# Will this change to a Trainium2 kernel pass its check?

The kernel runs 3 model parts in a row (gpt2xl, stablelm, starcoder3) on the 8 cores of one Trainium2 chip. It is written with Tile and Bass and kept as a source tree under src/, which a build step joins into one file. The check builds it, runs it in the instruction-level simulator with the race detector on, and compares the outputs with a reference. The source before the change passes.

## The change

~~~diff
--- a/src/gpt2xl/up.py
+++ b/src/gpt2xl/up.py
@@ -27,7 +27,7 @@
                 marks[f] = m.pe.tick(inst)
                 s.last(m.pe, bank.f32, m.wup if f < 6 else m.wup6)
             s.last(m.pe, *(m.h2T[0:1 + (ks[0] > 0)] if half else m.h2T[2:]))
-            if after_first and ks[0]:
+            if after_first:
                 after_first(marks[group[0]])
                 after_first = None
         for f in group:
--- a/src/schedule.py
+++ b/src/schedule.py
@@ -59,21 +59,22 @@
     exchanges.gather_h2(m, x, 0)
     with section(m, "project0") as s:
         mark = project.multiply(m, s, 0, 1, m.bank[2:4])
-        ready = norm2.centre(m, s, 0, mark)
+        keys3.turn(m, s, m.bank[4:8], range(3))
     exchanges.gather_h2(m, x, 1)
     with section(m, "keys") as s:
-        norm2.with_bias(m, s)
-        keys3.turn(m, s, m.bank[0:4], range(5))
-        norm2.turn(m, s, 0, m.bank[6:8], *ready)
-        keys3.turn(m, s, m.bank[0:4], range(5, 9))
+        keys3.turn(m, s, m.bank[4:8], range(3, 9))
+    with section(m, "up1a") as s:
+        ready = norm2.centre(m, s, 0, mark)
+        norm2.with_bias(m, s, *ready)
+        def loads_of_the_next(mark):
+            norm2.turn(m, s, 0, m.bank[4:6], *ready)
+            weights(m, s, [(m.wd2, "stablelm_w_down")], mark)
+            hidden2.up_weights(m, s)
+            down2.load_selectors(m, s)
+        up.run(m, s, 1, m.bank[0:4], ((0, 1, 2, 3),), loads_of_the_next)
     exchanges.gather_h2(m, x, 2)
-def gpt2xl_up(m):
-    def loads_of_the_next(mark):
-        weights(m, s, [(m.wd2, "stablelm_w_down")], mark)
-        hidden2.up_weights(m, s)
-        down2.load_selectors(m, s)
-    with section(m, "up1") as s:
-        up.run(m, s, 1, m.bank[0:4], ((0, 1, 2, 3), (4, 5, 6)), loads_of_the_next)
+    with section(m, "up1b") as s:
+        up.run(m, s, 1, m.bank[0:4], ((4, 5, 6),))
 def block(m, x, b, banks, before=None):
     with section(m, f"down{b}") as s:
         if before:
@@ -111,7 +112,8 @@
         second(s)
     enter3.gather_parts(m, x, 1)
     block(m, x, 3, low, lambda s: (enter3.selectors(m, s), down2.select(m, s, m.hid2, slice(64, 192))))
-    block(m, x, 4, high)
+    block(m, x, 4, high, lambda s: m.sp.wait(m.pe.tick(m.nc.tensor.matmul(m.bank[7].f32[:, 0:1], m.ident, m.zeros[:, 0:1], start=True, stop=True))))
+    exchanges.store_y0(m, 0)
     block(m, x, 5, low)
     m.todo.add(hidden2.units(m, m.bank[5:8]) + down2.units(m, (m.bank[7], m.bank[5], m.bank[6])))
 def starcoder3_enter(m, x):
@@ -140,7 +142,6 @@
         weights(m, s, [(m.wo3, "starcoder3_w_o")])
         m.todo.fill(s, 9)
         m.todo.flush(s)
-    exchanges.store_y0(m, 0)
     exchanges.store_y0(m, 1)
     down2.scatter_b(m, x, 0)
     with section(m, "rotary3") as s:
@@ -187,7 +188,6 @@
         constants3.gains(m, s, m.bank[5])
     phase(m, 4, [m.mixown, m.K24, m.V24], gpt2xl_attention)
     phase(m, 3, m.h2T, gpt2xl_middle)
-    gpt2xl_up(m)
     phase(m, 5, [*m.recv[0:2], m.h1A, m.h1B, m.y0all[0]], gpt2xl_down)
     phase(m, 15, [*m.recv[2:6], m.p16, m.p8, m.q72, m.kn, m.vn, m.mixall, m.recvA, m.recvB, m.y0all[1], m.y1all, m.y2],
           ahead, lambda m, x: starcoder3_attend(m, x, *starcoder3_enter(m, x)), starcoder3_leave)
~~~

## Review

The diff moves gpt2xl_up into gpt2xl_middle in src/schedule.py and shifts keys3.turn to banks 4 to 7. This look reads the schedule around the first hunk: which sections, banks and gathers stand before and after the moved calls?

~~~text
$ cat -n src/schedule.py | sed -n '28,100p'
28	    consts.pick(m, scratch[:, 0:128].rearrange("p (r a) -> p r a", r=8))
29	    constants3.pick8(m, scratch[:, 128:192].rearrange("p (r a) -> p r a", r=8))
30	    constants3.make(m)
31	    pads.first(m)
32	def gpt2xl_attention(m, x):
33	    head24.gather(m, x)
34	    state = ({}, {}, {})
35	    attention.run_a(m, state)
36	    exchanges.scatter_mix(m, x, 0)
37	    attention.run_b(m, state)
38	    exchanges.scatter_mix(m, x, 1)
39	    with section(m, "own") as s:
40	        project.residual(m, s)
41	        constants3.signed_sine(m, s)
42	    with section(m, "b_down") as s:
43	        loads.bias_down(m, s)
44	    with section(m, "head24") as s:
45	        head24.attend(m, s, m.bank[0:5])
46	def gpt2xl_middle(m, x):
47	    with section(m, "project1") as s:
48	        pad = norm2.pad(m, s)
49	        one = project.turned(m, s, 1, m.bank[0:2])
50	        keys3.load(m, s, m.Kn, "k_past", m.pe.mark())
51	        hidden2.gate_weights(m, s)
52	        pads.repeated(m, s)
53	        project.multiply(m, s, 1, 0, m.bank[2:4], *one)
54	        zero = project.turned(m, s, 0, m.bank[6:8])
55	        mark = project.multiply(m, s, 1, 1, m.bank[4:6])
56	        ready = norm2.centre(m, s, 1, mark)
57	        project.multiply(m, s, 0, 0, m.bank[0:2], *zero)
58	        norm2.turn(m, s, 1, m.bank[6:8], *ready, pad)
59	    exchanges.gather_h2(m, x, 0)
60	    with section(m, "project0") as s:
61	        mark = project.multiply(m, s, 0, 1, m.bank[2:4])
62	        ready = norm2.centre(m, s, 0, mark)
63	    exchanges.gather_h2(m, x, 1)
64	    with section(m, "keys") as s:
65	        norm2.with_bias(m, s)
66	        keys3.turn(m, s, m.bank[0:4], range(5))
67	        norm2.turn(m, s, 0, m.bank[6:8], *ready)
68	        keys3.turn(m, s, m.bank[0:4], range(5, 9))
69	    exchanges.gather_h2(m, x, 2)
70	def gpt2xl_up(m):
71	    def loads_of_the_next(mark):
72	        weights(m, s, [(m.wd2, "stablelm_w_down")], mark)
73	        hidden2.up_weights(m, s)
74	        down2.load_selectors(m, s)
75	    with section(m, "up1") as s:
76	        up.run(m, s, 1, m.bank[0:4], ((0, 1, 2, 3), (4, 5, 6)), loads_of_the_next)
77	def block(m, x, b, banks, before=None):
78	    with section(m, f"down{b}") as s:
79	        if before:
80	            before(s)
81	        down.run(m, s, b, banks)
82	    exchanges.scatter_part(m, x, b)
83	def gpt2xl_down(m, x):
84	    low, high = m.bank[0:4], m.bank[4:8]
85	    block(m, x, 0, high)
86	    block(m, x, 1, low)
87	    with section(m, "up0") as s:
88	        up.run(m, s, 0, high, [(f,) for f in range(3)])
89	        mark = finish.run(m, s, (0, 1), low, c2.STATS, enter2.statistics(m, s))
90	        centred = enter2.centre(m, s, mark)
91	        down2.residual(m, s, centred[0])
92	        down2.select(m, s, m.hidA, slice(0, 64))
93	        up.run(m, s, 0, high, [(f,) for f in range(3, 6)])
94	        enter2.turn(m, s, centred, low[0])
95	        up.run(m, s, 0, high, [(6,)])
96	    enter2.gather_a(m, x)
97	    with section(m, "part_b") as s:
98	        enter2.choose(m, s)
99	    enter2.gather_b(m, x)
100	    exchanges.send_y0(m, x, 0)
~~~

Before the change norm2.with_bias and norm2.turn ran in section keys, ahead of gather_h2 index 2; afterwards norm2.centre, with_bias and turn sit inside up1a, with turn called from after_first. This look follows the norm2 names: what do centre, with_bias and turn read, write and wait for, and what arguments do they take?

~~~text
$ cat -n src/gpt2xl/norm2.py | sed -n '1,75p'
1	from concourse import mybir
2	from src.common import flip, norm
3	from src.gpt2xl import config as c
4	from src.gpt2xl.norm1 import columns
5	ALU = mybir.AluOpType
6	CUT = 900
7	def pad(m, s):
8	    m.pool.settle()
9	    for t in m.h2own:
10	        mark = m.pool.tick(m.nc.gpsimd.memset(t[64:128, 12, :], 0.0))
11	    s.last(m.pool, *m.h2own)
12	    return mark
13	def centre(m, s, half, mark):
14	    rows = c.HALVES[half]
15	    st, mv, out, x = (t[rows] for t in (m.st[half], m.mv[half], m.xhat2, m.xres))
16	    root, mark = norm.scales(m, s, mv, c.EPS, norm.aggregate(m, s, st, mv, 4, mark))
17	    return [norm.centred(m, s, line, out[:, a:b], x[:, a:b], mv, one) for line, a, b, one in ((m.dve, 0, CUT, root), (m.act, CUT, c.D, mark))]
18	def turn(m, s, half, banks, *ready):
19	    gains, biases = columns(m, 30, 43)
20	    ps = flip.transposes(m, s, m.xhat2[c.HALVES[half]], [(128 * k, c.krows(k)) for k in range(c.KT)], banks, 7, *ready)
21	    flip.scaled(m, s, ps, lambda k: m.h2own[half][0:c.krows(k), k, :], gains, biases)
22	def with_bias(m, s, *read):
23	    m.pool.settle()
24	    m.pool.wait(*read)
25	    mark = m.pool.tick(m.nc.gpsimd.tensor_tensor(m.xres, m.xres, m.rowd, ALU.add))
26	    s.last(m.pool, m.xres, m.rowd)
27	    return mark
~~~

norm2.py shows centre splitting the work over dve and act, with_bias adding rowd into xres on pool after waiting its arguments, and turn writing h2own[0] through transposes. The diff also changes the guard of after_first in up.py. When does after_first run, and which h2T tiles, banks and marks do the matmuls of half 1 use?

~~~text
$ cat -n src/gpt2xl/up.py | sed -n '1,60p'
1	from concourse import mybir
2	from src.gpt2xl import config as c
3	ACT = mybir.ActivationFunctionType
4	def tokens(m, half, k):
5	    if not half:
6	        return m.h2T[2][:, :, k, :]
7	    return m.h2T[0][:, :, k, :] if k < c.CUT else m.h2T[1][:, :, k - c.CUT, :]
8	def leave(m, s, half, f, bank, read):
9	    m.act.wait(read)
10	    hid = m.hid[half][:, f, :] if f < 6 else m.hid6[half]
11	    dst = hid.rearrange("p (b o a) -> p o b a", b=3, o=8)
12	    src = bank.f32[:, 0:c.HALF].rearrange("p (o b a) -> p o b a", o=8, b=3)
13	    mark = m.act.tick(m.nc.scalar.activation(dst, src, ACT.Gelu_apprx_tanh, bias=m.cols1[:, 56 + f:57 + f]))
14	    bank.freed = (mark,)
15	    s.last(m.act, bank.f32, hid, m.cols1)
16	def run(m, s, half, banks, groups, after_first=None):
17	    for group in groups:
18	        marks = {}
19	        for ks in (range(c.CUT), range(c.CUT, c.KT)):
20	            for f in group:
21	                bank = banks[f % len(banks)]
22	                w = m.wup[:, :, 128 * f:128 * f + 128] if f < 6 else m.wup6
23	                if not ks[0]:
24	                    m.pe.wait(*bank.freed)
25	                for k in ks:
26	                    inst = m.nc.tensor.matmul(bank.f32[:, 0:c.HALF], w[:, k, :], tokens(m, half, k), start=k == 0, stop=k == c.KT - 1)
27	                marks[f] = m.pe.tick(inst)
28	                s.last(m.pe, bank.f32, m.wup if f < 6 else m.wup6)
29	            s.last(m.pe, *(m.h2T[0:1 + (ks[0] > 0)] if half else m.h2T[2:]))
30	            if after_first and ks[0]:
31	                after_first(marks[group[0]])
32	                after_first = None
33	        for f in group:
34	            leave(m, s, half, f, banks[f % len(banks)], marks[f])
~~~

after_first now runs after the first k range of group one, so its mark is the tick of matmuls k below CUT of f 0, with the groups of banks 0 to 3 still open, and h2T[1] used afterwards. The diff brings up.run of half 1, which was called between two phases, into the phase of gpt2xl_middle. Where does the plan of gpt2xl place these tiles?

~~~text
$ cat -n src/gpt2xl/plan.py | sed -n '1,75p'
1	from src.common.arena import BF16, F32
2	from src.gpt2xl import config as c
3	def place(m):
4	    p = m.arena.place
5	    m.hT = [p(f"hT{h}", "D", h * 9984, [128, c.KT, c.HALF]) for h in range(2)]
6	    tiles = ((9984, c.CUT), (15360, c.KT - c.CUT), (0, c.KT))
7	    m.h2T = [p(f"h2T{i}", "D", at, [128, 8, n, 48]) for i, (at, n) in enumerate(tiles)]
8	    m.recv = [p(f"recv{b}", "D", at, [128, c.D]) for b, at in enumerate((9984, 13184, 0, 3200, 6400, 9600))]
9	    m.wqk = p("wqk", "E", 0, [128, c.KT, 384])
10	    m.wv = p("wv", "E", 9984, [128, c.KT, 192])
11	    m.w24 = p("w24", "E", 14976, [128, c.KT, 192])
12	    m.xt = [p(f"xt{b}", "A", 3200 * b, [128, c.D]) for b in range(c.BLOCKS)]
13	    m.xhat = [p(f"centred{i}", "F", 3072 + 3200 * i, [128, c.D]) for i in range(3)]
14	    m.PT = [p(f"PT{i}", "F", 7680 + 4608 * i, [128, 6, c.HALF]) for i in range(2)]
15	    m.mix = [p(f"mix{h}", "F", 16896 + 1536 * h, [128, 3, 192]) for h in range(2)]
16	    m.mixown = p("mixown", "F", 0, [c.ROWS, 8, 192])
17	    m.mixT = [p(f"mixT{h}", "F", 4096 + 1248 * h, [128, c.KT, 48]) for h in range(2)]
18	    m.xhat2 = p("xhat2", "F", 7680, [c.ROWS, c.D])
19	    m.h2own = [p(f"h2own{h}", "F", 10880 + 1248 * h, [128, c.KT, 48]) for h in range(2)]
20	    m.part = [p(f"part{i}", "F", 4736 + 3200 * i, [128, c.D]) for i in range(2)]
21	    m.QT = [p(f"QT{h}", "G", 2304 * h, [128, c.SLOTS, c.HALF]) for h in range(2)]
22	    m.KTr = [p(f"KTr{h}", "G", 4608 + 2304 * h, [128, c.SLOTS, c.HALF]) for h in range(2)]
23	    m.V = p("V", "G", 9216, [128, c.BLOCKS, c.SLOTS, 65])
24	    m.hid = [p(f"hid{h}", "G", 5376 * h, [128, 6, c.HALF]) for h in range(2)]
25	    m.hid6 = [p(f"hid6{h}", "G", 5376 * h + 4608, [128, c.HALF]) for h in range(2)]
26	    m.y0 = p("y0own", "G", 10752, [c.ROWS, c.D])
27	    m.xres = p("xres", "H", 0, [c.ROWS, c.D], F32)
28	    m.wo = p("wo", "A", 0, [128, c.KT, c.D])
29	    m.wup = p("wup", "B", 0, [128, c.KT, c.FF])
30	    m.wdn = p("wdn", "B", 21504, [128, 6, c.D])
31	    m.wdn6 = p("wdn6", "B", 40704, [128, 400])
32	    m.wup6 = p("wup6", "F", 13408, [128, c.KT, 128])
33	    m.rowd = p("rowd", "G", 10752, [c.ROWS, c.D])
34	    m.stage1 = p("stage1", "H", 0, [26, 128])
35	    m.stage1b = p("stage1b", "H", 256, [3, 128])
36	    m.stage1c = p("stage1c", "H", 512, [33, 128])
37	    m.st = [p(f"st{i}", "K", at, [128, 4, 6], F32) for i, at in enumerate((2304, 2112))]
38	    m.mv = [p(f"mv{i}", "K", at, [128, 4], F32) for i, at in enumerate((2400, 2208))]
39	    m.mx = [p(f"mx{i}", "K", at, [128, 3, 2], F32) for i, at in enumerate((1760, 1824))]
40	    m.negm = p("negm", "K", 2432, [128, c.SLOTS, c.BLOCKS])
41	    m.rinv = [p(f"rinv{i}", "K", at, [128, 3], F32) for i, at in enumerate((2496, 2240))]
42	    m.bv = p("bv", "K", 2528, [128, 192])
43	    last_head(m, p)
44	def last_head(m, p):
45	    n, at = c.ROWS, 0
46	    for name, shape, dtype in (
47	            ("xown", [n, c.D], BF16), ("rowb", [n, c.D], BF16),
48	            ("hTown", [128, c.KT, n], BF16), ("b24", [n, 192], BF16), ("qkv24", [n, 192], BF16), ("kT24", [64, n], BF16),
49	            ("table0", [n, 8 * n], F32), ("table1", [n, 8 * n], F32), *((f"bound{i}", [n, 1], F32) for i in range(4)),
50	            ("mask240", [n, 8 * n], BF16), ("mask241", [n, 8 * n], BF16),
51	            ("mix24", [n, 64], BF16),
52	            ("K24", [128, 8, n], BF16),
53	            ("V24", [n, 8, 65], BF16), ("qT24", [128, n], BF16), ("P24", [n, 8, n], BF16),
54	            ("negm24", [n, 1], BF16), ("mx24", [n, 2], F32), ("rinv24", [n, 1], F32)):
55	        if name == "mix24":
56	            at = max(at, 20480)
57	        size = 4 if dtype == F32 else 2
58	        for d in shape[1:]:
59	            size *= d
60	        setattr(m, name, p(name, "C", at, shape, dtype))
61	        at += (size + 31) // 32 * 32
62	    m.tables, m.masks24 = [m.table0, m.table1], [m.mask240, m.mask241]
63	    m.bounds = [m.bound0, m.bound1, m.bound2, m.bound3]
~~~

Beside the plan, the diff names tiles and helpers whose definitions decide several hazards. This look searches all of src/ for section, phase, weights, wd2, y0all, store_y0 and zeros, among others: where are they defined and used?

~~~text
$ grep -rnE 'def (section|phase|weights|store_y0|gather_h2|up_weights|load_selectors|gate_weights|with_bias|settle|last|freed|tick|wait)\b|\bwd2\b|y0all|m\.zeros|with_bias|store_y0' src
src/schedule.py:20:def weights(m, s, names, *after):
src/schedule.py:65:        norm2.with_bias(m, s)
src/schedule.py:72:        weights(m, s, [(m.wd2, "stablelm_w_down")], mark)
src/schedule.py:143:    exchanges.store_y0(m, 0)
src/schedule.py:144:    exchanges.store_y0(m, 1)
src/schedule.py:175:def phase(m, sems, outs, *stages):
src/schedule.py:191:    phase(m, 5, [*m.recv[0:2], m.h1A, m.h1B, m.y0all[0]], gpt2xl_down)
src/schedule.py:192:    phase(m, 15, [*m.recv[2:6], m.p16, m.p8, m.q72, m.kn, m.vn, m.mixall, m.recvA, m.recvB, m.y0all[1], m.y1all, m.y2],
src/common/warm.py:3:    rhs = m.zeros.unsqueeze(1).to_broadcast([128, 8, 64])
src/common/warm.py:7:    s.last(m.pe, m.ident, m.zeros, bank.f32)
src/common/lines.py:6:    def tick(self, inst):
src/common/lines.py:10:    def wait(self, *marks):
src/common/lines.py:18:    def settle(self):
src/common/lines.py:23:    def last(self, line, *tensors):
src/common/lines.py:35:def section(m, name):
src/common/tables.py:13:    m.zeros = p("zeros", "K", 1600, [128, 64])
src/common/tables.py:17:    m.y0all = [m.nc.dram_tensor(f"y0all{n}", [8, rows, 1600], BF16)[:, :, :] for n, rows in enumerate((32, 64))]
src/common/consts.py:14:    g.memset(m.zeros, 0.0)
src/gpt2xl/norm2.py:22:def with_bias(m, s, *read):
src/gpt2xl/exchanges.py:4:def gather_h2(m, x, n):
src/gpt2xl/exchanges.py:10:    x.to_rank0(m.y0all[n], *(((0, m.y0[96:112, :]), (16, m.y0[0:48, :])) if n else ((0, m.y0[64:96, :]),)))
src/gpt2xl/exchanges.py:11:def store_y0(m, n):
src/gpt2xl/exchanges.py:13:        m.nc.sync.dma_start(m.outs[0][128 * b:128 * b + 128, :].rearrange("(r a) n -> r a n", r=8), m.y0all[n][:, 16 * i:16 * i + 16, :],
src/stablelm/down.py:10:def load_selectors(m, s):
src/stablelm/down.py:21:    m.pool.tick(m.nc.gpsimd.tensor_copy(m.wd2[OWN, 5, 0:c.DIN], m.y0[OWN, :]))
src/stablelm/down.py:22:    m.pool.tick(m.nc.gpsimd.tensor_copy(m.wd2[OWN, 5, c.DIN:c.D], m.y0[OWN, 0:c.D - c.DIN]))
src/stablelm/down.py:23:    s.last(m.pool, m.wd2, m.y0)
src/stablelm/down.py:31:    pairs = [(m.hid2[0:c.drows(f), f, :], m.wd2[0:c.drows(f), f, a:a + 512]) for f in range(c.FT)]
src/stablelm/plan.py:8:    m.wd2 = p("wd2", "A", 0, [128, c.FT, c.D])
src/stablelm/ahead.py:35:    chains = [[(m.hidA[0:c.drows(f), f, :], m.wd2[0:c.drows(f), f, a:a + 512]) for f in range(c.FT)] for a in (1024 * n, 1024 * n + 512)]
src/stablelm/hidden.py:8:def gate_weights(m, s):
src/stablelm/hidden.py:10:def up_weights(m, s):
~~~

The plans of gpt2xl and stablelm place wo and wd2 at region A offset 0; that of gpt2xl places rowd and y0own at G 10752, wup6 at F 13408 just past h2own[1]'s end, and xres at H. schedule.py:175 defines phase and store_y0 stands at 143. Where do the blocks of down and the store of y0all[0] stand?

~~~text
$ cat -n src/schedule.py | sed -n '96,175p'
96	    enter2.gather_a(m, x)
97	    with section(m, "part_b") as s:
98	        enter2.choose(m, s)
99	    enter2.gather_b(m, x)
100	    exchanges.send_y0(m, x, 0)
101	def ahead(m, x):
102	    low, high = m.bank[0:4], m.bank[4:8]
103	    block(m, x, 2, high)
104	    with section(m, "ahead") as s:
105	        ready = ahead2.hidden(m, s, m.bank[0:3], lambda mark: project3.load(m, s, mark))
106	        first = ahead2.down(m, s, 0, (m.bank[3], m.bank[4]), ready)
107	        second = ahead2.down(m, s, 1, (m.bank[5], m.bank[6]), ready)
108	        first(s)
109	    enter3.gather_parts(m, x, 0)
110	    with section(m, "ahead_b") as s:
111	        second(s)
112	    enter3.gather_parts(m, x, 1)
113	    block(m, x, 3, low, lambda s: (enter3.selectors(m, s), down2.select(m, s, m.hid2, slice(64, 192))))
114	    block(m, x, 4, high)
115	    block(m, x, 5, low)
116	    m.todo.add(hidden2.units(m, m.bank[5:8]) + down2.units(m, (m.bank[7], m.bank[5], m.bank[6])))
117	def starcoder3_enter(m, x):
118	    with section(m, "rows3") as s:
119	        keys3.load(m, s, m.V3, "v_past")
120	        mark = enter3.sums(m, s, m.bank[4])
121	        enter3.rows(m, s, mark)
122	        m.todo.fill(s)
123	        mark = enter3.spread(m, s, mark, m.bank[0])
124	        m.todo.fill(s)
125	        mark = enter3.centre(m, s, mark, m.bank[0])
126	        h3 = enter3.turn(m, s, mark, m.bank[1])
127	        m.todo.fill(s)
128	        project3.run(m, s, h3, m.bank[2])
129	        m.todo.flush(s)
130	    project3.scatter(m, x)
131	    down2.scatter_a(m, x)
132	    with section(m, "finish_b") as s:
133	        finish.run(m, s, (3, 4, 5), m.bank[0:4], c1.CHUNKS)
134	        finish.run(m, s, (2,), m.bank[0:4], c1.CHUNKS)
135	        m.todo.fill(s)
136	    exchanges.send_y0(m, x, 1)
137	    with section(m, "backlog") as s:
138	        enter3.own_columns(m, s)
139	        m.stream.load(s, m.bo3w, [(m.bo3w, m.ins["starcoder3_b_o"][None, :].partition_broadcast(24))])
140	        weights(m, s, [(m.wo3, "starcoder3_w_o")])
141	        m.todo.fill(s, 9)
142	        m.todo.flush(s)
143	    exchanges.store_y0(m, 0)
144	    exchanges.store_y0(m, 1)
145	    down2.scatter_b(m, x, 0)
146	    with section(m, "rotary3") as s:
147	        turned = rotary3.key(m, s)
148	        q = rotary3.query(m, s, m.bank[4], lambda: m.todo.fill(s, 2))
149	        m.todo.flush(s)
150	        m.act.tick(m.nc.scalar.activation(m.warm, m.minus_half, mybir.ActivationFunctionType.Exp))
151	        s.last(m.act, m.warm, m.minus_half)
152	    down2.scatter_b(m, x, 1)
153	    return q, turned
154	def starcoder3_attend(m, x, q, turned):
155	    past, new = m.bank[1:3], m.bank[3]
156	    with section(m, "scores3") as s:
157	        views, marks = scores3.past_scores(m, s, q, past)
158	        new_mark = scores3.new_scores(m, s, rotary3.key_columns(m, s, m.bank[4], turned), new)
159	        mark = scores3.minus_max(m, s, views, marks, new_mark, new, past, m.bank[0])
160	        warm.keep(m, s, m.bank[5], 3)
161	        marks = scores3.exponentials(m, s, views, mark, new, past)
162	    with section(m, "values3") as s:
163	        values3.run(m, s, marks, m.bank[4], m.bank[0])
164	    values3.gather(m, x)
165	    with section(m, "finish2") as s:
166	        down2.finish(m, s, m.bank[6])
167	    down2.send(m, x)
168	def starcoder3_leave(m, x):
169	    with section(m, "output3") as s:
170	        warm.keep(m, s, m.bank[5], 9)
171	        m.sp.wait(output3.run(m, s, m.bank[4]))
172	    down2.store(m)
173	    output3.gather(m, x)
174	    output3.store(m)
175	def phase(m, sems, outs, *stages):
~~~

The grep located tick, wait, settle, last and section in src/common/lines.py. What does a section do, and what ordering do wait, settle and last give between engines?

~~~text
$ cat -n src/common/lines.py | sed -n '1,75p'
1	from contextlib import contextmanager
2	class Line:
3	    def __init__(self, m, name, engine, step=1):
4	        self.name, self.e, self.sem, self.step = name, engine, m.tc.alloc_semaphore("line_" + name), step
5	        self.n, self.seen, self.part = 0, {}, None
6	    def tick(self, inst):
7	        inst.then_inc(self.sem, self.step)
8	        self.n += self.step
9	        return self, self.n, self.part
10	    def wait(self, *marks):
11	        for mark in marks:
12	            if mark is None or mark[2] != self.part or self.seen.get(mark[0].name, 0) >= mark[1]:
13	                continue
14	            self.seen[mark[0].name] = mark[1]
15	            self.e.wait_ge(mark[0].sem, mark[1])
16	    def mark(self):
17	        return self, self.n, self.part
18	    def settle(self):
19	        self.wait(self.mark())
20	class Section:
21	    def __init__(self, m, serial):
22	        self.m, self.ends, self.serial = m, {}, serial
23	    def last(self, line, *tensors):
24	        for t in tensors:
25	            name = t.tensor.name
26	            self.ends.setdefault(name, [self.m.arena.whole[name], {}])[1][line.name] = (line, line.n)
27	    def fill(self, done):
28	        for t, by in self.ends.values():
29	            for line, n in by.values():
30	                done.setdefault((line.sem, n), []).append(t)
31	        for line in self.m.lines:
32	            if line.n:
33	                done.setdefault((line.sem, line.n), [])
34	@contextmanager
35	def section(m, name):
36	    done, s = {}, Section(m, m.sections)
37	    m.sections += 1
38	    for line in m.lines:
39	        line.n, line.seen, line.part = 0, {}, s.serial
40	    with m.tc.tile_critical(name=name, done=done):
41	        yield s
42	        s.fill(done)
43	def make(m):
44	    nc = m.nc
45	    m.sections = 0
46	    m.pe, m.act, m.dve, m.pool, m.sp = (
47	        Line(m, n, e) for n, e in (("pe", nc.tensor), ("act", nc.scalar), ("dve", nc.vector), ("pool", nc.gpsimd), ("sp", nc.sync)))
48	    m.lines = [m.pe, m.act, m.dve, m.pool, m.sp]
~~~

lines.py shows marks from another section being skipped by wait, and section filling a done dict that it hands to tile_critical; schedule.py:143 shows store_y0 after the send of part 1. keys3.turn is now split over sections project0 and keys on banks 4 to 7. What does it wait for, which bank does each index take, and what does it mark as last?

~~~text
$ cat -n src/starcoder3/keys.py | sed -n '1,40p'
1	from src.common import flip
2	from src.starcoder3 import config as c
3	def load(m, s, dst, name, *after):
4	    src = m.ins["starcoder3_" + name].rearrange("t g (p j) e -> p g t (j e)", j=c.NJ)
5	    parts = [(dst[:, 3 * g:3 * g + 3, :, :].rearrange("p t j e -> p t (j e)"), src[:, g, :, :]) for g in range(2)]
6	    return m.stream.load(s, dst, parts, *after)
7	def turn(m, s, banks, portions=range(9), *ready):
8	    flat, out = (t.rearrange("p a j e -> p (a j) e") for t in (m.Kn, m.KT3))
9	    m.pe.wait(*ready)
10	    for n in portions:
11	        bank, w = banks[n % len(banks)], min(8, 66 - 8 * n)
12	        m.pe.wait(*bank.freed)
13	        for i in range(w):
14	            inst = m.nc.tensor.transpose(bank.bf16[:, 128 * i:128 * i + 128], flat[:, 8 * n + i, :], m.ident)
15	        mark = m.pe.tick(inst)
16	        s.last(m.pe, bank.f32, m.Kn, m.ident)
17	        dst = out[:, 8 * n:8 * n + w, :].rearrange("p a e -> p (a e)")
18	        flip.copied(m, s, (m.dve, m.act)[n % 2], dst, bank.bf16[:, 0:128 * w], mark, bank)
~~~

keys.py:7-18 takes banks by n modulo four, covers n 0 to 8 across the two ranges, reads Kn and writes KT3, whose place is unknown. The write to KT3 now shares section project0 with the multiply reading wo, and loads share up1a with xhat2, xres and rowd. Where do KT3 and Kn lie?

~~~text
$ grep -rnE '"KT3"|"Kn"|m\.KT3|def up_weights|m\.stream\.load\(s, (m\.(w|s|r)|t|dst)|p\(f?"(w[a-z]*[23]?|sel[a-z0-9]*|[a-z0-9_]*sel[a-z0-9]*|own|pick[a-z0-9]*|choose[a-z0-9]*|hid2|hidA|V3|Kn|KT3|y2|wp3|rowd|xres|ident|zeros)[^"]*", "' src
src/starcoder3/project.py:5:    ready = m.stream.load(s, m.w3s, [(m.w3s[:, i].rearrange("p (g j) n -> p g (j n)", j=4), w) for i, w in enumerate(short)], *after)
src/starcoder3/project.py:7:    m.stream.load(s, m.w3, [(m.w3[:, 4 * g:4 * g + 4, 0:384], w_q[:, g]) for g in range(6)])
src/starcoder3/plan.py:5:    m.KT3 = p("KT3", "A", 24576, [128, c.PAIRS, c.NJ, 128])
src/starcoder3/plan.py:6:    m.Kn = p("Kn", "E", 0, [128, c.PAIRS, c.NJ, 128])
src/starcoder3/plan.py:7:    m.V3 = p("V3", "B", 21504, [128, c.PAIRS, c.NJ, 128])
src/starcoder3/plan.py:8:    m.w3 = p("w3", "B", 0, [128, c.KT, 448])
src/starcoder3/plan.py:9:    m.w3s = p("w3s", "E", 13312, [128, 2, c.KT, 32])
src/starcoder3/plan.py:13:    m.wo3 = p("wo3", "B", 0, [128, c.KT, 384])
src/starcoder3/plan.py:16:    m.pick8 = p("pick8", "K", 3808, [128, 48])
src/starcoder3/scores.py:15:                inst = m.nc.tensor.matmul(view[:, j, 12 * a:12 * a + 12], m.KT3[:, a, 7 * i + j, :], m.qT3[:, 12 * a:12 * a + 12],
src/starcoder3/scores.py:19:    s.last(m.pe, m.KT3, m.qT3, *(b.f32 for b in past))
src/starcoder3/keys.py:6:    return m.stream.load(s, dst, parts, *after)
src/starcoder3/keys.py:8:    flat, out = (t.rearrange("p a j e -> p (a j) e") for t in (m.Kn, m.KT3))
src/schedule.py:22:        m.stream.load(s, dst, tiled(dst, m.ins[name]), *after)
src/common/tables.py:5:    m.ident = p("ident", "K", 0, [128, 128])
src/common/tables.py:11:    m.pick = p("pick", "K", 4064, [128, 112])
src/common/tables.py:13:    m.zeros = p("zeros", "K", 1600, [128, 64])
src/common/tables.py:14:    m.warm = p("warm", "K", 1728, [128, 1], F32)
src/gpt2xl/head24.py:42:    marks = [m.stream.load(s, dst, [(dst, t[0:8 * N][None, :].partition_broadcast(N))]) for dst, t in zip(m.tables, (keys, queries))]
src/gpt2xl/plan.py:9:    m.wqk = p("wqk", "E", 0, [128, c.KT, 384])
src/gpt2xl/plan.py:10:    m.wv = p("wv", "E", 9984, [128, c.KT, 192])
src/gpt2xl/plan.py:11:    m.w24 = p("w24", "E", 14976, [128, c.KT, 192])
src/gpt2xl/plan.py:27:    m.xres = p("xres", "H", 0, [c.ROWS, c.D], F32)
src/gpt2xl/plan.py:28:    m.wo = p("wo", "A", 0, [128, c.KT, c.D])
src/gpt2xl/plan.py:29:    m.wup = p("wup", "B", 0, [128, c.KT, c.FF])
src/gpt2xl/plan.py:30:    m.wdn = p("wdn", "B", 21504, [128, 6, c.D])
src/gpt2xl/plan.py:31:    m.wdn6 = p("wdn6", "B", 40704, [128, 400])
src/gpt2xl/plan.py:32:    m.wup6 = p("wup6", "F", 13408, [128, c.KT, 128])
src/gpt2xl/plan.py:33:    m.rowd = p("rowd", "G", 10752, [c.ROWS, c.D])
src/gpt2xl/vectors.py:15:    return m.stream.load(s, t, [(t[0:1, :], q(0, 128)), (t[1:2, 0:64], q(128, 64)), (t[1:2, 64:128], k(0, 64)), (t[2:3, :], k(64, 128))])
src/gpt2xl/vectors.py:21:    m.stream.load(s, m.stage1c, parts)
src/gpt2xl/vectors.py:25:    m.stream.load(s, m.stage2, parts)
src/gpt2xl/vectors.py:27:    m.stream.load(s, m.stage3, parts)
src/gpt2xl/vectors.py:29:        m.stream.load(s, dst, [(dst, i["starcoder3_" + name][0:1, :].to_broadcast([72, 64]))])
src/gpt2xl/loads.py:11:    return m.stream.load(s, dst, todo)
src/gpt2xl/loads.py:25:    m.stream.load(s, m.wo, tiled(m.wo, m.ins["gpt2xl_w_o"]), *after)
src/gpt2xl/loads.py:27:    m.stream.load(s, m.wup, tiled(m.wup, m.ins["gpt2xl_w_up"]))
src/gpt2xl/loads.py:29:    m.stream.load(s, m.wdn, tiled(m.wdn, w[0:768, :]))
src/gpt2xl/loads.py:30:    m.stream.load(s, m.wdn6, [(m.wdn6[32 * n:32 * n + 32, :], w[768:800, 400 * n:400 * n + 400]) for n in range(4)])
src/gpt2xl/loads.py:32:    m.stream.load(s, m.rowb, [(m.rowb, m.ins["gpt2xl_b_o"][None, :].partition_broadcast(c.ROWS))])
(54 lines in all)
~~~

The grep puts KT3 at A 24576, inside wo's range from A 0, and Kn at E 0; keys.py:14-18 passes each copy the pe mark taken after its transposes. Still open is where the stablelm loads issued in up1a land relative to K 2304 (st0), F 7680 (xhat2), G 10752 (rowd) and H. Where do up_weights, gate_weights and the selectors write?

~~~text
$ grep -rnE 'p\(|stream\.load|def (load_selectors|up_weights|gate_weights|choose)|dma_start|memset|for .* in \(\(|^ +\("' src/stablelm
src/stablelm/down.py:10:def load_selectors(m, s):
src/stablelm/down.py:18:    m.stream.load(s, m.sel, [(m.sel[OWN, :], t[bass.ds(m.pid, 1)].rearrange("r p n -> (r p) n"))])
src/stablelm/down.py:54:    for to, n, src in ((0, 8, m.y1all[:, 0:8, :]), (64, 16, m.y1all[4:8, 8:24, :]), (128, 16, m.y1all[0:4, 8:24, :])):
src/stablelm/down.py:55:        m.nc.sync.dma_start(m.outs[1][to:to + 64, :].rearrange("(r a) n -> r a n", a=n), src, cond=m.pid == 0, max_dma_last_dim=2048)
src/stablelm/plan.py:5:    m.wg = p("wg", "C", 0, [128, c.KT, 640])
src/stablelm/plan.py:6:    m.wu = p("wu", "C", 20480, [128, c.KT, 640])
src/stablelm/plan.py:7:    m.wgu = p("wgu", "C", 40960, [128, c.KT, 128])
src/stablelm/plan.py:8:    m.wd2 = p("wd2", "A", 0, [128, c.FT, c.D])
src/stablelm/plan.py:9:    m.sel = p("sel", "G", 14976, [96, c.NA + c.NB])
src/stablelm/plan.py:10:    m.xhatl = p("xhatl", "E", 8192, [96, c.D])
src/stablelm/plan.py:11:    m.gained = p("gained", "E", 12288, [128, 256], F32)
src/stablelm/plan.py:12:    m.h1own = p("h1own", "G", 13952, [128, 2, c.KT, 16])
src/stablelm/plan.py:13:    m.h1sel = p("h1sel", "F", 4096, [128, c.KT, 16])
src/stablelm/plan.py:14:    m.h1A = p("h1A", "E", 0, [128, 8, 256])
src/stablelm/plan.py:15:    m.h1B = p("h1B", "E", 4096, [128, 8, 256])
src/stablelm/plan.py:16:    m.siluA = p("siluA", "G", 5376, [128, c.FT, c.NA], F32)
src/stablelm/plan.py:17:    m.hidA = p("hidA", "F", 11136, [128, c.FT, c.NA])
src/stablelm/plan.py:18:    m.partA = [p(f"partA{n}", "F", 2048 * n, [64, c.D // 2]) for n in range(2)]
src/stablelm/plan.py:19:    m.recvA = p("recvA", "F", 12672, [64, c.D])
src/stablelm/plan.py:20:    m.hid2 = p("hid2", "G", 5376, [128, c.FT, c.NB])
src/stablelm/plan.py:21:    m.silu = [p(f"silu{i}", "G", 6912 + 512 * i, [128, c.NB], F32) for i in range(2)]
src/stablelm/plan.py:22:    m.part2 = [p(f"part2{n}", "G", 2048 * n, [128, 1024]) for n in range(2)]
src/stablelm/plan.py:23:    m.recvB = p("recvB", "E", 8192, [128, c.D])
src/stablelm/plan.py:24:    m.y1 = p("y1own", "C", 0, [24, c.D])
src/stablelm/plan.py:25:    m.st2 = p("st2", "K", 1824, [96, 5, 6], F32)
src/stablelm/plan.py:26:    m.mv2 = p("mv2", "K", 2272, [96, 4], F32)
src/stablelm/enter.py:38:def choose(m, s):
src/stablelm/enter.py:40:    m.stream.load(s, m.h1sel, [(m.h1sel.rearrange("p k a -> p (k a)"), flat[:, bass.ds(m.pid // 4 * 256, 256)])], reads=(m.h1own,))
src/stablelm/ahead.py:25:    for lo, hi, bank, up in ((0, 3, banks[1], ups[0]), (3, 5, banks[2], ups[1])):
src/stablelm/hidden.py:8:def gate_weights(m, s):
src/stablelm/hidden.py:9:    m.stream.load(s, m.wg, tiled(m.wg, m.ins["stablelm_w_gate"][:, 0:640]))
src/stablelm/hidden.py:10:def up_weights(m, s):
src/stablelm/hidden.py:12:    m.stream.load(s, m.wu, tiled(m.wu, u[:, 0:640]))
src/stablelm/hidden.py:13:    m.stream.load(s, m.wgu, tiled(m.wgu[:, :, 0:64], g[:, 640:704]) + tiled(m.wgu[:, :, 64:128], u[:, 640:704]))
~~~

The stablelm loads land at A 0 (wd2), C 20480 and 40960 (wu, wgu) and G 14976 (sel), apart from rowd at G 10752 and xhat2. recv0 and recv1 share region D with h2T0 and h2T1, which up1b now reads inside the phase of gpt2xl_middle. How does phase at schedule.py:175 bound the stages?

~~~text
$ cat -n src/schedule.py | sed -n '175,200p'
175	def phase(m, sems, outs, *stages):
176	    with exchange.opened(m, outs, sems) as cc:
177	        x = exchange.Phase(m, cc)
178	        for stage in stages:
179	            stage(m, x)
180	        assert x.used == sems, x.used
181	def run(m):
182	    prologue(m)
183	    front.run(m)
184	    with section(m, "vectors") as s:
185	        consts.turned(m, s, m.stage1c, m.cols1, 30, 33, m.bank[6])
186	        consts.turned(m, s, m.stage2, m.cols2, 0, 32, m.bank[7])
187	        constants3.gains(m, s, m.bank[5])
188	    phase(m, 4, [m.mixown, m.K24, m.V24], gpt2xl_attention)
189	    phase(m, 3, m.h2T, gpt2xl_middle)
190	    gpt2xl_up(m)
191	    phase(m, 5, [*m.recv[0:2], m.h1A, m.h1B, m.y0all[0]], gpt2xl_down)
192	    phase(m, 15, [*m.recv[2:6], m.p16, m.p8, m.q72, m.kn, m.vn, m.mixall, m.recvA, m.recvB, m.y0all[1], m.y1all, m.y2],
193	          ahead, lambda m, x: starcoder3_attend(m, x, *starcoder3_enter(m, x)), starcoder3_leave)
~~~

Phase bounds its stages with exchange.opened, whose body these lines do not show, nor how outs are claimed. Weightier is project0: wo and KT3 overlap in region A, and one section now holds both. plan.py imports src.common.arena, which owns place and whole. Does placement there treat overlapping tiles as slots to be released, or as views of one region?

~~~text
$ cat -n src/common/arena.py | sed -n '1,80p'
1	from concourse import mybir
2	BF16, F32 = mybir.dt.bfloat16, mybir.dt.float32
3	P = 128
4	SLAB = 212_800
5	ZONE = dict(
6	    A=0,
7	    B=41_600,
8	    C=84_800,
9	    D=129_856,
10	    E=149_824,
11	    F=166_720,
12	    G=186_688,
13	    H=202_112,
14	    K=208_512,
15	)
16	class Bank:
17	    def __init__(self, nc, n):
18	        self.f32 = nc.alloc_psum_tensor(f"bank{n}", [P, 512], F32)[:]
19	        self.bf16 = self.f32.bitcast(BF16)
20	        self.freed = ()
21	class Arena:
22	    def __init__(self, nc):
23	        self.nc = nc
24	        self.base = (nc.sbuf_base + 31) // 32 * 32
25	        self.slab = nc.alloc_sbuf_tensor("slab", [P, SLAB], mybir.dt.uint8)
26	        self.bank = [Bank(nc, n) for n in range(8)]
27	        self.whole = {b.f32.tensor.name: b.f32 for b in self.bank}
28	    def place(self, name, zone, at, shape, dtype=BF16):
29	        size = 4 if dtype == F32 else 2
30	        for n in shape[1:]:
31	            size *= n
32	        start = ZONE[zone] + at
33	        assert start % 32 == 0 and start + size <= SLAB, (name, start, size)
34	        t = self.nc.alloc_sbuf_tensor_at(name, list(shape), dtype, offset=self.base + start)[:]
35	        self.whole[t.tensor.name] = t
36	        return t
~~~

arena.py:28-36 shows tensors fixed at byte addresses without slots to release, so KT3 over wo is only an order question, which keys.py:14-18 answers through the pe mark. exchange.opened, the flip and norm helpers and the treatment of tensors absent from done remain unread. Does the check accept the changed kernel?

## Verdict

1. The change moves keys3.turn to banks 4-7 from project0 on, moves centre, with_bias and turn of half 0 into up1a, and moves store_y0(0) after block 4.
2. KT3 (A 24576) lies inside wo (A 0), now in one section. keys.py:14-18 hands each copy a pe mark taken after the multiplies, in pe order; arena.py:28-36 has no slots. The overwrite likely has its order.
3. with_bias overwrites xres. Formerly the section boundary ordered it after centre; now norm2.py:24 waits for both marks of centre, from the same section.
4. The stale mark from project0 is skipped by lines.py:12. The statistics then need the section dependency, likely present; project.multiply was not read, so this stays open.
5. In up1a the banks 0-3 stay open while turn uses 4 and 5. turn needs centre, which stands ahead, and the Gelu reads of up.py:33-34 come later, so these lines show no cycle.
6. up.py:31 now passes an earlier mark. wd2 ends where KT3 starts if its size is 24576, which was not printed; wu, wgu and sel lie in C and at G 14976.
7. The matmul on bank 7 in block 4 precedes down.run on pe; its missing last for ident and zeros, and exchange.opened, stay open.
8. The heaviest risk is step 2; it likely comes out ordered, so the kernel likely passes.

Forecast: passes.

## The check

~~~text
tile_stack_gpt2xl_stablelm_starcoder3.py: 46 modules, 1852 lines
Relative error of output 0 in the simulator: 3.959e-03
Relative error of output 1 in the simulator: 5.808e-03
Relative error of output 2 in the simulator: 6.412e-03
1 passed
~~~

## What the pass rests on

The check passed, and in the printed lines the wait in norm2.py:24 is the one order named in up1a between the reads of centre and the overwrite of xres. norm2.py:2 imports norm from src.common. Do the marks that centred returns cover the reads of xres, and which engine runs each part?

~~~text
$ cat -n src/common/norm.py | sed -n '1,60p'
1	from concourse import mybir
2	ALU = mybir.AluOpType
3	ACT = mybir.ActivationFunctionType
4	def stats(m, s, src, chunks, st, mv, ready, again=0):
5	    nc, n = m.nc, len(chunks)
6	    m.dve.wait(*ready)
7	    for i, (a, size) in enumerate(chunks):
8	        mark = m.dve.tick(nc.vector.bn_stats(st[:, i, :], src[:, a:a + size]))
9	    return aggregate(m, s, st, mv, n, mark, again)
10	def aggregate(m, s, st, mv, n, mark, again=0):
11	    nc = m.nc
12	    m.dve.wait(mark)
13	    if again:
14	        m.dve.wait(m.dve.tick(nc.vector.tensor_copy(st[:, n:n + again, :], st[:, 0:again, :])))
15	    mark = m.dve.tick(nc.vector.bn_aggr(mv[:, 0:2], st[:, 0:n + again, :]))
16	    s.last(m.dve, st, mv)
17	    return mark
18	def scales(m, s, mv, eps, mark, bias=True):
19	    g, lo, n = m.nc.gpsimd, mv.start_partition(), mv.shape[0]
20	    m.dve.wait(mark)
21	    m.pool.wait(m.dve.tick(m.nc.vector.tensor_scalar(mv[:, 1:2], mv[:, 1:2], eps, None, ALU.add)))
22	    m.pool.settle()
23	    root = m.pool.tick(g.tensor_tensor(mv[:, 2:3], mv[:, 1:2], m.minus_half[lo:lo + n, :], ALU.pow))
24	    s.last(m.dve, mv)
25	    if bias:
26	        m.pool.wait(root)
27	        mark = m.pool.tick(g.tensor_scalar(mv[:, 3:4], mv[:, 0:1], mv[:, 2:3], -1.0, ALU.mult, ALU.mult))
28	    s.last(m.pool, mv, m.minus_half)
29	    return root, mark
30	def centred(m, s, line, out, src, mv, *ready):
31	    line.wait(*ready)
32	    if line is m.act:
33	        inst = m.nc.scalar.activation(out, src, ACT.Identity, bias=mv[:, 3:4], scale=mv[:, 2:3])
34	    else:
35	        inst = m.nc.vector.tensor_scalar(out, src, mv[:, 0:1], mv[:, 2:3], ALU.subtract, ALU.mult)
36	    mark = line.tick(inst)
37	    s.last(line, out, src, mv)
38	    return mark
~~~

norm.py:31-38 shows each part of centre ticking after it reads its slice of xres, one on dve and one on act, and norm.py:23-27 puts the scales on pool just ahead of with_bias, so pool gets no later mark by itself. Does the kernel fail once with_bias starts without the marks of centre?

The argument *ready makes pool wait in norm2.py:24 for the dve and act ticks of centre before with_bias overwrites xres. In the same section both engines read slices of xres, and lines.py orders engines there through waits on marks. Without it, with_bias still waits, through settle, for pool's own tick of norm.py:27, the tick that act also awaits, so pool may add rowd into xres while dve and act still read the old rows.

~~~diff
--- a/src/schedule.py
+++ b/src/schedule.py
@@ -65,7 +65,7 @@
         keys3.turn(m, s, m.bank[4:8], range(3, 9))
     with section(m, "up1a") as s:
         ready = norm2.centre(m, s, 0, mark)
-        norm2.with_bias(m, s, *ready)
+        norm2.with_bias(m, s)
         def loads_of_the_next(mark):
             norm2.turn(m, s, 0, m.bank[4:6], *ready)
             weights(m, s, [(m.wd2, "stablelm_w_down")], mark)
~~~

The build likely succeeds and the simulator likely stops with a data race, RaceCondition, between the pool write of xres in with_bias and a dve or act read of xres in centre.

~~~text
tile_stack_gpt2xl_stablelm_starcoder3.py: 46 modules, 1852 lines
E   concourse.bass_interp.WorkerRaceCondition: Worker process crashed during simulation: 3 (exit code 1), 5 (exit code 1), 6 (exit code 1)
E   Worker 3 raised bass_rust.RaceCondition: Single-core race (core 2)
E   WRITE(timed_kernel/xres_150) without proper synchronization with prior op READ(timed_kernel/xres_150) which is DVE instruction #181, but this WRITE is only synchronized with DVE instructions through #180.
E   Prior Instruction I-1948 : DVE TensorScalarPtr wait:S[line_pool]>=32 out=[dt.bfloat16@timed_kernel/xhat2_135_set:[[1600, 48], [1, 900]]] in=[dt.float32@timed_kernel/xres_150_set:[[1600, 48], [1, 900]], dt.float32@timed_kernel/mv0_162_set:[[4, 48], [1, 1]], dt.float32@timed_kernel/mv0_162_set+2:[[4, 48], [1, 1]]] op0=AluOpType.subtract reverse0=False op1=AluOpType.mult reverse1=False apply_transpose=False is_tensor_scalar_addr=False is_scalar_tensor_tensor=False is_tensor_tensor_scan=False negate_second_output=False  update:S[line_dve]++1 layer=timed_kernel
E   Current Instruction I-1952 :  PL TensorTensor wait:S[line_pe]>=118 out=[dt.float32@timed_kernel/xres_150_set:[[1600, 112], [1, 1600]]] in=[dt.float32@timed_kernel/xres_150_set:[[1600, 112], [1, 1600]], dt.bfloat16@timed_kernel/rowd_156_set:[[1600, 112], [1, 1600]]] op=AluOpType.add  update:S[line_pool]++1 layer=timed_kernel
E   Prior READ AP: PhysicalAccessPattern(ap=[[1600, 48], [1, 900]], offset=0, dtype=dt.float32, dynamic_ap_info=None, memref='timed_kernel/xres_150', memsetref='timed_kernel/xres_150_set', shape_register=None, bass_ap=None)
E   Current WRITE AP: PhysicalAccessPattern(ap=[[1600, 112], [1, 1600]], offset=0, dtype=dt.float32, dynamic_ap_info=None, memref='timed_kernel/xres_150', memsetref='timed_kernel/xres_150_set', shape_register=None, bass_ap=None)
E   Shadow view of prior READ:1160
E   Shadow view of current WRITE:777
E   Prior Instruction Traceback:
E     File "test_sim_stack_gpt2xl_stablelm_starcoder3.py", line 1161, in test_tile_stack_gpt2xl_stablelm_starcoder3
E       _rtest()
E     File "test_sim_stack_gpt2xl_stablelm_starcoder3.py", line 867, in test_tile_stack_gpt2xl_stablelm_starcoder3
E       _ret = tile_stack_gpt2xl_stablelm_starcoder3_kernel(tc, ins, outs)
E     File "src/main.py:30, in tile_stack_gpt2xl_stablelm_starcoder3_kernel
E       schedule__run(m)
E     File "src/schedule.py:190, in schedule__run
E       schedule__phase(m, 3, m.h2T, schedule__gpt2xl_middle)
E     File "src/schedule.py:180, in schedule__phase
E       stage(m, x)
E     File "src/schedule.py:67, in schedule__gpt2xl_middle
E       ready = gpt2xl_norm2__centre(m, s, 0, mark)
E     File "src/gpt2xl/norm2.py:17, in gpt2xl_norm2__centre
E       return [common_norm__centred(m, s, line, out[:, a:b], x[:, a:b], mv, one) for line, a, b, one in ((m.dve, 0, gpt2xl_norm2__CUT, root), (m.act, gpt2xl_norm2__CUT, gpt2xl_config__D, mark))]
E     File "src/common/norm.py:35, in common_norm__centred
E       inst = m.nc.vector.tensor_scalar(out, src, mv[:, 0:1], mv[:, 2:3], common_norm__ALU.subtract, common_norm__ALU.mult)
E   Current Instruction Traceback:
E     File "test_sim_stack_gpt2xl_stablelm_starcoder3.py", line 1161, in test_tile_stack_gpt2xl_stablelm_starcoder3
E       _rtest()
E     File "test_sim_stack_gpt2xl_stablelm_starcoder3.py", line 867, in test_tile_stack_gpt2xl_stablelm_starcoder3
E       _ret = tile_stack_gpt2xl_stablelm_starcoder3_kernel(tc, ins, outs)
E     File "src/main.py:30, in tile_stack_gpt2xl_stablelm_starcoder3_kernel
E       schedule__run(m)
E     File "src/schedule.py:190, in schedule__run
E       schedule__phase(m, 3, m.h2T, schedule__gpt2xl_middle)
E     File "src/schedule.py:180, in schedule__phase
E       stage(m, x)
E     File "src/schedule.py:68, in schedule__gpt2xl_middle
E       gpt2xl_norm2__with_bias(m, s)
E     File "src/gpt2xl/norm2.py:25, in gpt2xl_norm2__with_bias
E       mark = m.pool.tick(m.nc.gpsimd.tensor_tensor(m.xres, m.xres, m.rowd, gpt2xl_norm2__ALU.add))
E   caused by RuntimeError: in instruction I-1952: OpDebugInfo(OpDebugInfoData { op_name: None, tensorizer_id: None, filename: Some("tile_stack_gpt2xl_stablelm_starcoder3.py"), lineno: Some(866), bass_funcname: Some("gpt2xl_norm2__with_bias"), kernel_name: Some("test_tile_stack_gpt2xl_stablelm_starcoder3:timed_kernel"), 
E   (The other workers' errors are in this exception's `raised`, and on stderr.)
1 failed
~~~

## Why

The change puts norm2.centre of half 0 and norm2.with_bias into one section, up1a. In src/gpt2xl/norm2.py, centre reads slices of xres on dve and act, and with_bias overwrites xres on pool. Passing *ready makes pool wait for the marks of both reads. The changed kernel passed; with *ready removed, worker 3 (core 2) raised RaceCondition: the write of xres was synchronized with DVE only through instruction #180, while the read was #181. Both marks were removed together and that report names the dve read, so the runs isolate neither the act mark nor the change's other orders.

In these versions, with_bias's overwrite of xres held where it stood in a later section than centre of half 0 or waited for its marks in the same section, and failed where it shared the section without that wait.

Read before the verdict: src/schedule.py:28-100, src/gpt2xl/norm2.py:1-75, src/gpt2xl/up.py:1-60, src/gpt2xl/plan.py:1-75, src/schedule.py:96-175, src/common/lines.py:1-75, src/starcoder3/keys.py:1-40, src/schedule.py:175-200, src/common/arena.py:1-80.
